# Will this change to a Trainium2 kernel pass its check?

The kernel runs 3 model parts in a row (sdxl, openelm, qwen317) on the 8 cores of one Trainium2 chip. It is written with Tile and Bass and kept as a source tree under src/, which a build step joins into one file. The check builds it, runs it in the instruction-level simulator with the race detector on, and compares the outputs with a reference. The source before the change passes.

## The change

~~~diff
--- a/src/main.py
+++ b/src/main.py
@@ -45,12 +45,12 @@
         stream.go("e_down", "q_down", hold=["rsR"])
         hand_over.run(k)
         e_qkv.exchange(k)
-        hand_over.send_out(k)
-        stream.go("q_gate0", "q_gate1", hold=["kvR"])
-        hand_over.store_out(k)
+        stream.go("q_gate0", hold=["kvR"])
         e_attn.run(k)
         e_ffn.gather(k)
-        stream.go("q_up0", "q_up1", hold=["e_hR"])
+        hand_over.send_out(k)
+        stream.go("q_gate1", "q_up0", "q_up1", hold=["e_hR"])
+        hand_over.store_out(k)
         e_ffn.run(k)
         e_ffn.exchange(k)
         q_intake.run(k)
--- a/src/openelm/ffn.py
+++ b/src/openelm/ffn.py
@@ -45,7 +45,7 @@
     t = k.t
     with section(k, "openelm_ffn") as s:
         s.act.eng.preload_act_table(Act.Silu)
-        warm(s, 12, 3, 1)
+        warm(s, 10, 3, 1)
         clear(s, t["y1R"])
         banks = Banks(s)
         down(s, banks, up(s, banks))
@@ -54,7 +54,7 @@
         s.finished(s.dve, t["e_sil"], t["e_hid"], *k.pair)
 def gather(k):
     t = k.t
-    all_gather(k, [(t["e_hR"][:], t["e_hS"][:].rearrange("p k n -> p (k n)"))])
+    all_gather(k, [(t["e_hR"][:], t["e_hS"][:].rearrange("p k n -> p (k n)"))], block=True)
 def exchange(k):
     t = k.t
     scatter_sums(k, t["e_rsR"], [t["e_rsS0"], t["e_rsS1"]], 4)
--- a/src/openelm/plan.py
+++ b/src/openelm/plan.py
@@ -16,7 +16,7 @@
     ("kvR", 139776, [128, 3, 256], BF16, "e_kv", "e_attn"),
     ("e_hR", 150528, [128, 8, 384], BF16, "e_ag", "e_ffn"),
     ("e_rsR", 156672, [128, 8, 384], BF16, "e_rs", "q_in"),
-    ("y1R", 166912, [128, 8, 384], BF16, "e_ffn", "q_sum"),
+    ("y1R", 61440, [128, 8, 384], BF16, "e_ffn", "q_sum"),
     ("ste", 132352, [128, 32], F32, "e_in", "q_in"),
     ("e_xn", 177152, [128, 384], BF16, "e_in", "e_attn"),
     ("e_hT", 178176, [128, 12, 32], BF16, "e_in", "e_in"),
--- a/src/openelm/qkv.py
+++ b/src/openelm/qkv.py
@@ -62,5 +62,5 @@
 def exchange(k):
     t = k.t
     send(k, [(t["kvR"][:].rearrange("p j (r e) -> p j r e", r=8), t["e_kvS"][:].rearrange("p (j e) -> p j e", j=3), "repeat",
-              "R p j e -> S p j R e", {})], [t["kvR"][:]], block=True)
+              "R p j e -> S p j R e", {})], [t["kvR"][:]])
 
--- a/src/sdxl/attn.py
+++ b/src/sdxl/attn.py
@@ -53,6 +53,7 @@
     def mix(self, i):
         s, t, m = self.s, self.s.k.t, SLOTS[i]
         heads = range(2 * i, 2 * i + m // 64)
+        warm(s, 2, 3, 1)
         for hd in heads:
             s.pe.wait(*self.put[hd])
         mp = s.k.pair[2 + i // 2][:, i % 2, 0:256]
--- a/src/sdxl/cross_kv.py
+++ b/src/sdxl/cross_kv.py
@@ -2,10 +2,17 @@
 from src.common.exchange import all_gather
 from src.common.fold import add_row, halves
 from src.common.order import section
+def spread(s, i, pair):
+    n, lane = add_row(s, pair, s.k.t["rows6"][:, 2 + i, :], alone=True), (s.dve, s.act)[i % 2]
+    lane.wait(s.pe, n)
+    out, src = halves(s.k.t["norm4"][:, i, :]), pair[:, :, 0:320]
+    return lane, lane.did(lane.eng.tensor_copy(out, src) if lane is s.dve else lane.eng.copy(out, src))
 def run(k):
     t = k.t
     with section(k, "cross_kv") as s:
         pe, act, dve = s.pe, s.act, s.dve
+        spread(s, 0, k.pair[0])
+        spread(s, 1, k.pair[1])
         put = []
         for half in range(2):
             ps = k.pair[3][:, half, :].bitcast(BF16).rearrange("p (k n) -> p k n", k=8)
@@ -16,23 +23,19 @@
             lane, out = (act, dve)[half], t["memT"][:, 8 * half:8 * half + 8, :]
             lane.wait(pe, n)
             put.append((lane, lane.did(lane.eng.tensor_copy(out, ps) if half else lane.eng.copy(out, ps))))
+        free = spread(s, 2, k.pair[2])
+        pe.wait(*put[1])
+        spread(s, 3, k.pair[3])
+        pe.wait(*free)
         ps = k.pair[2][:, 0, 0:320].rearrange("p (a n) -> p a n", a=2)
         for kk in range(16):
             pe.wait(*put[kk // 8])
             inst = pe.eng.matmul(ps, t["memT"][:, kk, :], t["s_wckv"][:, :, kk, :], start=kk == 0, stop=kk == 15)
-        n = pe.did(inst)
-        act.wait(pe, n)
+        act.wait(pe, pe.did(inst))
         act.did(act.eng.copy(t["ckvS"][:, :], k.pair[2][:, 0, 0:320]))
-        for i in range(4):
-            n, lane = add_row(s, k.pair[i % 2], t["rows6"][:, 2 + i, :], alone=True), (dve, act)[i % 2]
-            lane.wait(pe, n)
-            out, src = halves(t["norm4"][:, i, :]), k.pair[i % 2][:, :, 0:320]
-            n = lane.did(lane.eng.tensor_copy(out, src) if lane is dve else lane.eng.copy(out, src))
-            if i < 2:
-                pe.wait(lane, n)
         s.finished(pe, t["mem"], t["memT"], t["s_wckv"], t["ident"], t["rows6"], t["lanes2"])
-        s.finished(act, t["memT"], t["ckvS"], t["norm4"], k.pair[3], k.pair[2], k.pair[1])
-        s.finished(dve, t["memT"], t["norm4"], k.pair[3], k.pair[0])
+        s.finished(act, t["memT"], t["ckvS"], t["norm4"], k.pair[1], k.pair[2], k.pair[3])
+        s.finished(dve, t["memT"], t["norm4"], k.pair[0], k.pair[2], k.pair[3])
 def exchange(k):
     t = k.t
     all_gather(k, [(t["ckR"][:], t["ckvS"][:, 0:160]), (t["cvR"][:], t["ckvS"][:, 160:320])])
--- a/src/sdxl/ffn.py
+++ b/src/sdxl/ffn.py
@@ -60,7 +60,7 @@
     t = k.t
     with section(k, "sdxl_ffn") as s:
         s.act.eng.preload_act_table(Act.Gelu_apprx_tanh)
-        warm(s, 18, 3, 1)
+        warm(s, 11, 3, 1)
         clear(s, t["y0R"])
         make_orders(s)
         tables.make(s)
--- a/src/sdxl/plan.py
+++ b/src/sdxl/plan.py
@@ -23,7 +23,7 @@
     ("h3Ra", 146432, [128, 8, 320], BF16, "s_ag", "s_ffn"),
     ("h3Rb", 151552, [128, 8, 320], BF16, "s_ag", "s_ffn"),
     ("rsR", 156672, [128, 8, 640], BF16, "s_rs", "e_in"),
-    ("y0R", 166912, [128, 8, 640], BF16, "s_ffn", "e_ag"),
+    ("y0R", 166912, [128, 8, 640], BF16, "s_ffn", "e_ffn"),
     *((f"x{j}", 156672 + 2560 * j, [128, 1280], BF16, "setup", "s_self") for j in range(2)),
     *((f"xn{j}", 161792 + 2560 * j, [128, 1280], BF16, "s_self", "s_self") for j in range(2)),
     ("junk", 146432, [128, 1280], BF16, "s_self", "s_self"),
@@ -56,6 +56,6 @@
     ("hid", 187392, [128, 5, 512], BF16, "s_ffn", "s_ffn"),
     ("gel", 192512, [128, 2, 512], BF16, "s_ffn", "s_ffn"),
     *((f"rsS{m}", 194560 + 2560 * m, [128, 1280], BF16, "s_ffn", "s_rs") for m in range(4)),
-    ("y0", 204800, [128, 640], BF16, "e_in", "e_ag"),
+    ("y0", 204800, [128, 640], BF16, "e_in", "e_ffn"),
 ]
 
~~~

## Review

Nothing has been printed beyond the diff. The first hunk in src/main.py moves hand_over.send_out and hand_over.store_out, and shifts q_gate1 into the later stream.go call of q_up0 and q_up1. What is the full order of sections around these lines, and where do cross_kv, e_attn and q_intake stand in it?

~~~text
$ cat -n src/main.py | sed -n '1,80p'
1	from src.common import consts, setup
2	from src.common.kernel import Kernel
3	from src.common.order import section
4	from src.common.stream import Stream
5	from src.openelm import attn as e_attn, ffn as e_ffn, hand_over, loads as e_loads, plan as e_plan, qkv as e_qkv, tables
6	from src.qwen317 import ffn as q_ffn, intake as q_intake, loads as q_loads, plan as q_plan
7	from src.sdxl import attn, cross_kv, ffn, loads as s_loads, plan as s_plan, qkv, rows
8	STEPS = ["setup", "s_self", "s_ckv", "s_mix", "s_oproj", "s_cq", "s_rows", "s_ag", "s_ffn", "s_rs", "e_in", "e_kv", "e_attn", "e_ag", "e_ffn", "e_rs",
9	         "q_in", "q_ag", "q_ffn", "q_rs", "q_sum", "end"]
10	ALL8, FOUR = ("core_a", "core_b", "hbm"), ("core_a", "core_b")
11	def input_shard_spec():
12	    spec = {n: (None, FOUR) for n in ("sdxl_w_q", "sdxl_w_k", "sdxl_w_v")}
13	    for n in ("sdxl_w_ck", "sdxl_w_cv", "sdxl_w_gate", "sdxl_w_up", "openelm_w_gate", "openelm_w_up", "qwen317_w_gate", "qwen317_w_up"):
14	        spec[n] = (None, ALL8)
15	    for n in ("sdxl_w_down", "openelm_w_down", "qwen317_w_down"):
16	        spec[n] = (ALL8, None)
17	    return spec | {"sdxl_b_gate": (ALL8,), "sdxl_b_up": (ALL8,)}
18	def tile_stack_sdxl_openelm_qwen317_kernel(tc, ins, outs):
19	    k = Kernel(tc, ins, outs, STEPS)
20	    t = k.t
21	    for table in (consts.REGIONS, s_plan.REGIONS, e_plan.REGIONS, q_plan.REGIONS):
22	        t.place_all(table)
23	    stream = Stream(k, s_loads.loads(k) | e_loads.loads(k) | q_loads.loads(k))
24	    with tc.manual_schedule():
25	        stream.go("x", "qkv")
26	        stream.go("mem", "wo", "wcq")
27	        setup.load_first(k)
28	        with section(k, "constants") as s:
29	            consts.make(s)
30	        qkv.run(k)
31	        qkv.exchange(k)
32	        setup.load(k)
33	        attn.run(k)
34	        attn.exchange(k)
35	        cross_kv.run(k)
36	        cross_kv.exchange(k)
37	        stream.go("wco", "gate", "up", hold=["mixR", "ckR", "cvR"])
38	        rows.run(k)
39	        ffn.gather(k)
40	        setup.burst(k, "small_tables", k.pool, tables.small_loads(k))
41	        stream.go("down", "e_qkv", "e_wo", "e_up", hold=["h3Ra", "h3Rb"])
42	        ffn.run(k)
43	        ffn.exchange(k)
44	        hand_over.finish(k)
45	        stream.go("e_down", "q_down", hold=["rsR"])
46	        hand_over.run(k)
47	        e_qkv.exchange(k)
48	        hand_over.send_out(k)
49	        stream.go("q_gate0", "q_gate1", hold=["kvR"])
50	        hand_over.store_out(k)
51	        e_attn.run(k)
52	        e_ffn.gather(k)
53	        stream.go("q_up0", "q_up1", hold=["e_hR"])
54	        e_ffn.run(k)
55	        e_ffn.exchange(k)
56	        q_intake.run(k)
57	        q_ffn.gather(k)
58	        q_intake.send_out(k)
59	        q_intake.store_out(k)
60	        q_ffn.run(k)
61	        q_ffn.exchange(k)
62	        q_ffn.finish(k)
~~~

The order shows cross_kv.run at line 35 between attn.exchange and cross_kv.exchange, and e_attn.run and e_ffn.gather after the store. In the new cross_kv, pe waits put[1] before the add_row into pair[3], while put[0] belongs to act. What do the transposes at lines 10 to 18 wait for before the change?

~~~text
$ cat -n src/sdxl/cross_kv.py | sed -n '1,40p'
1	from src.common.arena import BF16
2	from src.common.exchange import all_gather
3	from src.common.fold import add_row, halves
4	from src.common.order import section
5	def run(k):
6	    t = k.t
7	    with section(k, "cross_kv") as s:
8	        pe, act, dve = s.pe, s.act, s.dve
9	        put = []
10	        for half in range(2):
11	            ps = k.pair[3][:, half, :].bitcast(BF16).rearrange("p (k n) -> p k n", k=8)
12	            for i in range(8):
13	                kk = 8 * half + i
14	                inst = pe.eng.transpose(ps[:, i, :], t["mem"][:, 128 * kk:128 * kk + 128], t["ident"][:, :])
15	            n = pe.did(inst)
16	            lane, out = (act, dve)[half], t["memT"][:, 8 * half:8 * half + 8, :]
17	            lane.wait(pe, n)
18	            put.append((lane, lane.did(lane.eng.tensor_copy(out, ps) if half else lane.eng.copy(out, ps))))
19	        ps = k.pair[2][:, 0, 0:320].rearrange("p (a n) -> p a n", a=2)
20	        for kk in range(16):
21	            pe.wait(*put[kk // 8])
22	            inst = pe.eng.matmul(ps, t["memT"][:, kk, :], t["s_wckv"][:, :, kk, :], start=kk == 0, stop=kk == 15)
23	        n = pe.did(inst)
24	        act.wait(pe, n)
25	        act.did(act.eng.copy(t["ckvS"][:, :], k.pair[2][:, 0, 0:320]))
26	        for i in range(4):
27	            n, lane = add_row(s, k.pair[i % 2], t["rows6"][:, 2 + i, :], alone=True), (dve, act)[i % 2]
28	            lane.wait(pe, n)
29	            out, src = halves(t["norm4"][:, i, :]), k.pair[i % 2][:, :, 0:320]
30	            n = lane.did(lane.eng.tensor_copy(out, src) if lane is dve else lane.eng.copy(out, src))
31	            if i < 2:
32	                pe.wait(lane, n)
33	        s.finished(pe, t["mem"], t["memT"], t["s_wckv"], t["ident"], t["rows6"], t["lanes2"])
34	        s.finished(act, t["memT"], t["ckvS"], t["norm4"], k.pair[3], k.pair[2], k.pair[1])
35	        s.finished(dve, t["memT"], t["norm4"], k.pair[3], k.pair[0])
36	def exchange(k):
37	    t = k.t
38	    all_gather(k, [(t["ckR"][:], t["ckvS"][:, 0:160]), (t["cvR"][:], t["ckvS"][:, 160:320])])
~~~

Lines 10 to 18 show put[0] as an act copy of half 0 of k.pair[3] and put[1] as a dve copy of half 1; no wait on put[0] precedes the new pair[3] add_row in the diff. What do add_row and halves, imported at line 3, write, and do they wait for anything?

~~~text
$ cat -n src/common/fold.py | sed -n '1,60p'
1	from src.common.arena import BF16
2	from src.common.kernel import Act, Alu
3	from src.common.warm import warm
4	EPS_LN, EPS_RMS = 1e-5, 1e-6
5	def halves(ap):
6	    return ap.rearrange("p (a n) -> p a n", a=2)
7	def start_from(s, pair, resid, ident, bias):
8	    for b in range(2):
9	        s.pe.eng.matmul(pair[:, b, 0:320], ident[:, :], resid[:, 320 * b:320 * b + 320], start=True, stop=False)
10	    add_row(s, pair, bias)
11	def add_row(s, pair, row, alone=False):
12	    for b in range(2):
13	        inst = s.pe.eng.matmul(pair[:, b, 0:320], s.k.t["lanes2"][:, :], row[:, 320 * b:320 * b + 320], start=alone, stop=alone)
14	    return s.pe.did(inst)
15	def project(s, pair, lhs, w, steps, first=True):
16	    pe = s.pe
17	    for i in steps:
18	        for b in range(2):
19	            for c in range(2):
20	                col = 640 * c + 320 * b
21	                inst = pe.eng.matmul(pair[64 * c:64 * c + 64, b, 0:320], lhs(i), w(i)[:, col:col + 320],
22	                                     start=first and i == steps[0], stop=i == steps[-1])
23	    return pe.did(inst)
24	def layer_norm(s, pair, n, gain, bias, xg, xn, st, small, spare):
25	    k, pe, act, dve = s.k, s.pe, s.act, s.dve
26	    bn, mom, tot = st[:, 0:12].rearrange("p (a b) -> p a b", b=6), st[:, 12:14], st[:, 14:18]
27	    warm(s, 5, *spare)
28	    dve.wait(pe, n)
29	    for b in range(2):
30	        m = dve.did(dve.eng.bn_stats(out=bn[:, b, :], in_=pair[:, b, 0:320]))
31	    dve.wait(dve, m)
32	    dve.wait(dve, dve.did(dve.eng.bn_aggr(out=mom, in_=bn)))
33	    m = dve.did(dve.eng.scalar_tensor_tensor(out=mom[:, 1:2], in0=mom[:, 0:1], scalar=mom[:, 0:1], in1=mom[:, 1:2], op0=Alu.mult, op1=Alu.add))
34	    pe.wait(dve, m)
35	    m = pe.did(pe.eng.matmul(small[:, 0:2], k.t["pair2"][:, :], mom, start=True, stop=True))
36	    warm(s, 6, *spare)
37	    dve.wait(pe, m)
38	    dve.wait(dve, dve.did(dve.eng.tensor_copy(tot[:, 0:2], small[:, 0:2])))
39	    m = dve.did(dve.eng.scalar_tensor_tensor(out=tot[:, 2:3], in0=tot[:, 0:1], scalar=tot[:, 0:1], in1=tot[:, 1:2], op0=Alu.mult, op1=Alu.subtract))
40	    act.wait(dve, m)
41	    r = tot[:, 3:4]
42	    act.wait(act, act.did(act.eng.activation(r, tot[:, 2:3], Act.Ln, scale=-1.0, bias=k.eps[EPS_LN])))
43	    a = act.did(act.eng.activation(r, r, Act.Exp, scale=-0.5))
44	    dve.wait(dve, dve.did(dve.eng.scalar_tensor_tensor(out=halves(xg[:]), in0=pair[:, :, 0:320], scalar=tot[:, 0:1], in1=halves(gain), op0=Alu.subtract, op1=Alu.mult)))
45	    dve.wait(act, a)
46	    return dve.did(dve.eng.scalar_tensor_tensor(out=xn[:], in0=xg[:], scalar=r, in1=bias, op0=Alu.mult, op1=Alu.add))
47	def turn(s, xn, n, out, bank):
48	    k, pe, dve = s.k, s.pe, s.dve
49	    ps = bank.bitcast(BF16)[:, 0:640].rearrange("p (j n) -> p j n", j=5)
50	    pe.wait(dve, n)
51	    for j in range(5):
52	        inst = pe.eng.transpose(ps[:, j, :], xn[:, 128 * j:128 * j + 128], k.t["ident"][:, :])
53	    dve.wait(pe, pe.did(inst))
54	    return dve.did(dve.eng.tensor_copy(out[:].rearrange("p (c j) n -> p j c n", c=2), ps.rearrange("p j (c n) -> p j c n", c=2)))
~~~

src/sdxl/cross_kv.py imports section at line 4 from src/common/order and calls did, wait and finished at lines 15, 17 and 33, among others. How do wait and did count, and does an engine wait cover another engine's earlier work?

~~~text
$ cat -n src/common/order.py | sed -n '1,70p'
1	from contextlib import contextmanager
2	class Lane:
3	    def __init__(self, name, eng, sem):
4	        self.name, self.eng, self.sem = name, eng, sem
5	        self.start()
6	    def start(self):
7	        self.n, self.seen = 0, {}
8	    def did(self, inst):
9	        inst.then_inc(self.sem, 1)
10	        self.n += 1
11	        return self.n
12	    def wait(self, lane, n=None):
13	        n = lane.n if n is None else n
14	        if self.seen.get(lane.name, 0) < n:
15	            self.eng.wait_ge(lane.sem, n)
16	            self.seen[lane.name] = n
17	class Section:
18	    def __init__(self, k, done):
19	        self.k, self.done, self.last = k, done, []
20	        self.pe, self.act, self.dve, self.pool = (k.lanes[n] for n in ("pe", "act", "dve", "pool"))
21	        for lane in k.lanes.values():
22	            lane.start()
23	    def ready(self, lane, n, *tensors):
24	        self.done.setdefault((lane.sem, n), []).extend(t[:] for t in tensors)
25	    def finished(self, lane, *tensors):
26	        self.last.append((lane, tensors))
27	    def close(self):
28	        for lane, tensors in self.last:
29	            self.ready(lane, lane.n, *tensors)
30	@contextmanager
31	def section(k, name):
32	    done = {}
33	    with k.tc.tile_critical(name=name, done=done):
34	        s = Section(k, done)
35	        yield s
36	        s.close()
~~~

fold.py lines 11 to 14 write columns 0:320 of both halves with no wait, and order.py lines 12 to 16 wait on one named lane. Hazards: pair[3] half 0 (put[0], act); y1R bytes at 61440; longer y0 and y0R; warm in mix; block flags; queue order. Which places in docs describe race detection?

~~~text
$ grep -rnE '(?i)(data race|race detector|happens.before|vector.?clock|semaphore race)' docs
(nothing)
~~~

The diff adds warm(s, 2, 3, 1) to mix in src/sdxl/attn.py, before the waits on self.put. Which PSUM banks do the mix and its surrounding score and put steps hold there, and which engine reads bank 1 of k.pair[3] while the added warm may write it?

~~~text
$ cat -n src/sdxl/attn.py | sed -n '1,80p'
1	from src.common.arena import BF16
2	from src.common.consts import make_pairs
3	from src.common.exchange import send
4	from src.common.kernel import Act, Alu, AX
5	from src.common.order import section
6	from src.common.warm import warm
7	from src.sdxl.qkv import SLOTS
8	class Heads:
9	    def __init__(self, s):
10	        self.s = s
11	        self.exp, self.norm, self.turned, self.put = {}, {}, {}, {}
12	    def cols(self, u):
13	        st = self.s.k.t["st2"]
14	        return st[:, 3 * u:3 * u + 1], st[:, 3 * u + 1:3 * u + 2], st[:, 3 * u + 2:3 * u + 3]
15	    def scores(self, u):
16	        s, t = self.s, self.s.k.t
17	        hd, j = u // 2, u % 2
18	        i, rows = hd // 2, slice(64 * (hd % 2), 64 * (hd % 2) + 64)
19	        ps, (nmax, tot, _) = s.k.pair[0][:, u % 2, :], self.cols(u)
20	        if u > 1:
21	            s.pe.wait(*self.exp[u - 2])
22	        for half, keys in enumerate((t["kTo"], t["kTr"])):
23	            inst = s.pe.eng.matmul(ps[:, 256 * half:256 * half + 256], t["qT"][rows, i, 128 * j:128 * j + 128], keys[rows, i, :], start=True, stop=True)
24	        s.dve.wait(s.pe, s.pe.did(inst))
25	        n = s.dve.did(s.dve.eng.tensor_reduce(out=nmax, in_=ps, axis=AX.X, op=Alu.max, negate=True))
26	        s.act.wait(s.dve, n)
27	        if u >= 4:
28	            s.act.wait(s.pe, self.turned[u - 4])
29	        self.exp[u] = (s.act, s.act.did(s.act.eng.activation(t["P"][:, u % 4, :], ps, Act.Exp, bias=nmax, accum_out=tot)))
30	    def normalize(self, u):
31	        s, dve = self.s, self.s.dve
32	        _, tot, inv = self.cols(u)
33	        P = s.k.t["P"][:, u % 4, :]
34	        dve.wait(*self.exp[u])
35	        dve.wait(dve, dve.did(dve.eng.reciprocal(inv, tot)))
36	        self.norm[u] = dve.did(dve.eng.tensor_scalar(out=P, in0=P, scalar1=inv, scalar2=None, op0=Alu.mult))
37	    def turn(self, u):
38	        s, t, hd, j = self.s, self.s.k.t, u // 2, u % 2
39	        pt = s.k.pair[1][:, hd % 2, :].bitcast(BF16).rearrange("p (k n) -> p k n", k=4)
40	        s.pe.wait(s.dve, self.norm[u])
41	        if hd >= 2:
42	            s.pe.wait(*self.put[hd - 2])
43	        for kt in range(4):
44	            inst = s.pe.eng.transpose(pt[:, kt, 128 * j:128 * j + 128], t["P"][:, u % 4, 128 * kt:128 * kt + 128], t["ident"][:, :])
45	        self.turned[u] = s.pe.did(inst)
46	        if j:
47	            lane = s.dve if hd % 2 else s.act
48	            lane.wait(s.pe, self.turned[u])
49	            if hd >= 2:
50	                lane.wait(s.pe, self.mixed)
51	            out = t["PT"][:, hd % 2]
52	            self.put[hd] = (lane, lane.did(lane.eng.tensor_copy(out, pt) if hd % 2 else lane.eng.copy(out, pt)))
53	    def mix(self, i):
54	        s, t, m = self.s, self.s.k.t, SLOTS[i]
55	        heads = range(2 * i, 2 * i + m // 64)
56	        for hd in heads:
57	            s.pe.wait(*self.put[hd])
58	        mp = s.k.pair[2 + i // 2][:, i % 2, 0:256]
59	        for kt in range(4):
60	            v = (t["vo"], t["vr"])[kt // 2][:, kt % 2, :]
61	            for hd in heads:
62	                p = 64 * (hd % 2)
63	                inst = s.pe.eng.matmul(mp[p:p + 64, :], v[:, 64 * hd:64 * hd + 64], t["PT"][:, hd % 2, kt, :], start=kt == 0, stop=kt == 3)
64	        self.mixed = s.pe.did(inst)
65	        s.act.wait(s.pe, self.mixed)
66	        s.act.did(s.act.eng.copy(t["mixS"][0:m, :, i, :], mp[0:m, :].rearrange("p (r u) -> p r u", u=32)))
67	def run(k):
68	    t = k.t
69	    with section(k, "attn") as s:
70	        make_pairs(s)
71	        heads = Heads(s)
72	        heads.scores(0)
73	        heads.scores(1)
74	        warm(s, 8, 3, 1)
75	        heads.normalize(0)
76	        for u in range(2, 10):
77	            heads.scores(u)
78	            warm(s, 1 + u % 2, 3, 1)
79	            heads.normalize(u - 1)
80	            heads.turn(u - 2)
~~~

The diff moves y1R to offset 61440 and extends y0R and y0 to e_ffn. Which regions in src/ have offsets between 55000 and 69999 or between 166912 and 177151 or are computed from such a base, and until which step do they live?

~~~text
$ grep -rnE ', (5[0-9]{4}|6[0-9]{4}|4[0-9]{4}|3[0-9]{4}|16[6-9][0-9]{3}|17[0-7][0-9]{3}|20[0-9]{4})( \+ [0-9a-z *]+)?, \[|class Arena|def place' src
src/sdxl/plan.py:8:    ("s_wcq", 60160, [128, 10, 1280], BF16, "setup", "s_cq"),
src/sdxl/plan.py:16:    ("rows6", 166912, [2, 6, 640], BF16, "setup", "s_rows"),
src/sdxl/plan.py:26:    ("y0R", 166912, [128, 8, 640], BF16, "s_ffn", "e_ag"),
src/sdxl/plan.py:32:    ("hT", 177152, [128, 10, 256], BF16, "s_self", "s_self"),
src/sdxl/plan.py:40:    ("mixS", 202752, [128, 8, 3, 32], BF16, "setup", "s_ckv"),
src/sdxl/plan.py:41:    ("xr", 204800, [128, 640], BF16, "setup", "s_oproj"),
src/sdxl/plan.py:54:    ("f_xn", 177152, [128, 640], BF16, "s_rows", "s_rows"),
src/sdxl/plan.py:59:    ("y0", 204800, [128, 640], BF16, "e_in", "e_ag"),
src/qwen317/plan.py:9:    ("y2R", 53248, [128, 4, 512], BF16, "q_sum", "end"),
src/qwen317/plan.py:10:    ("q_xn", 177152, [128, 512], BF16, "q_in", "q_in"),
src/qwen317/plan.py:17:    ("y2", 201728, [64, 512], BF16, "q_sum", "end"),
src/common/arena.py:5:class Arena:
src/common/arena.py:11:    def place(self, name, offset, shape, dtype, first, last):
src/common/arena.py:23:    def place_all(self, table):
src/common/consts.py:5:def places(group):
src/common/consts.py:18:    ("vstage0", 209152, [5, 512], BF16, "setup", "s_self"),
src/common/consts.py:19:    ("vstage1", 206080, [5, 1536], BF16, "setup", "s_rows"),
src/openelm/plan.py:4:    ("e_wkv", 44032, [128, 2, 12, 192], BF16, "s_ag", "e_in"),
src/openelm/plan.py:5:    ("e_wo", 53248, [128, 6, 1536], BF16, "s_ag", "e_attn"),
src/openelm/plan.py:9:    ("e_tab", 207360, [96, 4, 5, 32], F32, "s_ffn", "e_in"),
src/openelm/plan.py:10:    ("e_mask", 209920, [128, 256], BF16, "s_ffn", "e_attn"),
src/openelm/plan.py:15:    ("e_ik", 206080, [128, 256], BF16, "s_ffn", "s_ffn"),
src/openelm/plan.py:19:    ("y1R", 166912, [128, 8, 384], BF16, "e_ffn", "q_sum"),
src/openelm/plan.py:21:    ("e_xn", 177152, [128, 384], BF16, "e_in", "e_attn"),
src/openelm/plan.py:37:    ("y1", 200704, [128, 384], BF16, "q_in", "q_ag"),
src/build.py:181:    def place(name):
~~~

attn.py line 58 keeps mixes in banks picked from k.pair[2 + i // 2][:, i % 2], and run lines 74 and 78 already warm 3, 1; e_wo at 53248 ends at e_attn, before y1R starts. The grep in docs printed no line. Which plan entries in src/ live through e_ag, e_ffn or later, near 61440, 166912 and 204800?

~~~text
$ grep -rnE '\[.*\], [A-Z0-9]+, "\w+", "(e_ag|e_ffn|e_rs|q_\w+|end)"\)' src
src/sdxl/plan.py:15:    ("resid", 133376, [128, 640], F32, "s_oproj", "end"),
src/sdxl/plan.py:26:    ("y0R", 166912, [128, 8, 640], BF16, "s_ffn", "e_ag"),
src/sdxl/plan.py:59:    ("y0", 204800, [128, 640], BF16, "e_in", "e_ag"),
src/qwen317/plan.py:3:    ("q_wg", 0, [128, 16, 768], BF16, "s_rs", "q_ffn"),
src/qwen317/plan.py:4:    ("q_wu", 24576, [128, 16, 768], BF16, "e_kv", "q_ffn"),
src/qwen317/plan.py:5:    ("q_wdn", 105472, [128, 6, 2048], BF16, "s_rs", "q_ffn"),
src/qwen317/plan.py:6:    ("pickQ", 211136, [128, 64], F32, "s_ffn", "q_sum"),
src/qwen317/plan.py:7:    ("q_hR", 147456, [128, 8, 192], BF16, "q_ag", "q_ffn"),
src/qwen317/plan.py:8:    ("q_rsR", 156672, [64, 8, 512], BF16, "q_rs", "q_sum"),
src/qwen317/plan.py:9:    ("y2R", 53248, [128, 4, 512], BF16, "q_sum", "end"),
src/qwen317/plan.py:10:    ("q_xn", 177152, [128, 512], BF16, "q_in", "q_in"),
src/qwen317/plan.py:11:    ("q_hS", 178176, [128, 12, 16], BF16, "q_in", "q_ag"),
src/qwen317/plan.py:12:    ("q_hT", 179200, [128, 16, 128], BF16, "q_ffn", "q_ffn"),
src/qwen317/plan.py:13:    ("q_sil", 183296, [128, 2, 384], BF16, "q_ffn", "q_ffn"),
src/qwen317/plan.py:14:    ("q_hn", 184832, [128, 768], BF16, "q_ffn", "q_ffn"),
src/qwen317/plan.py:15:    ("q_hid", 187392, [128, 6, 128], BF16, "q_ffn", "q_ffn"),
src/qwen317/plan.py:16:    *((f"q_rsS{n}", 194560 + 1024 * n, [128, 512], BF16, "q_ffn", "q_rs") for n in range(4)),
src/qwen317/plan.py:17:    ("y2", 201728, [64, 512], BF16, "q_sum", "end"),
src/common/consts.py:13:    ("ident", 130048, [128, 128], BF16, "setup", "end"),
src/common/consts.py:14:    ("pair2", 130560, [128, 128], F32, "setup", "end"),
src/common/consts.py:15:    ("pair4", 131072, [128, 128], F32, "setup", "end"),
src/common/consts.py:17:    ("vecs1", 131680, [128, 50], F32, "s_rows", "end"),
src/common/consts.py:20:    ("epsc", 211904, [128, 2], F32, "setup", "end"),
src/common/consts.py:22:    ("identf", 211968, [128, 128], F32, "setup", "end"),
src/openelm/plan.py:6:    ("e_wg", 71680, [128, 12, 448], BF16, "s_ag", "e_ffn"),
src/openelm/plan.py:7:    ("e_wu", 82432, [128, 12, 448], BF16, "s_ag", "e_ffn"),
src/openelm/plan.py:8:    ("e_wdn", 93184, [112, 4, 1536], BF16, "s_rs", "e_ffn"),
src/openelm/plan.py:11:    ("permE", 210432, [128, 128], BF16, "setup", "q_in"),
src/openelm/plan.py:17:    ("e_hR", 150528, [128, 8, 384], BF16, "e_ag", "e_ffn"),
src/openelm/plan.py:18:    ("e_rsR", 156672, [128, 8, 384], BF16, "e_rs", "q_in"),
src/openelm/plan.py:19:    ("y1R", 166912, [128, 8, 384], BF16, "e_ffn", "q_sum"),
src/openelm/plan.py:20:    ("ste", 132352, [128, 32], F32, "e_in", "q_in"),
src/openelm/plan.py:33:    ("e_hS", 189440, [128, 12, 32], BF16, "e_attn", "e_ag"),
src/openelm/plan.py:34:    ("e_hid", 190208, [112, 4, 256], BF16, "e_ffn", "e_ffn"),
src/openelm/plan.py:35:    ("e_sil", 192512, [112, 2, 256], BF16, "e_ffn", "e_ffn"),
src/openelm/plan.py:36:    *((f"e_rsS{m}", 194560 + 3072 * m, [128, 1536], BF16, "e_ffn", "e_rs") for m in range(2)),
src/openelm/plan.py:37:    ("y1", 200704, [128, 384], BF16, "q_in", "q_ag"),
~~~

The diff drops block=True from the send in src/openelm/qkv.py and adds it to all_gather in src/openelm/ffn.py; cross_kv.py line 2 imports all_gather and attn.py line 3 imports send from src/common/exchange. What do send and all_gather do with block, and which arrivals release the readers?

~~~text
$ cat -n src/common/exchange.py | sed -n '1,75p'
1	from src.common.peers import arms, route
2	ALL = [list(range(8))]
3	def send(k, sends, acquire, block=False):
4	    with k.tc.collective(replica_groups=ALL, shared_outs=acquire, sems=1) as cc:
5	        (recv,) = cc.sems
6	        inc = 0
7	        for dst, src, kind, pattern, sizes in sends:
8	            inc += cc.remote_dma_broadcast_einops(dst, src, remote_sem=recv, sizes=sizes or None, **{kind: pattern})
9	        cc.wait_inc(recv, inc, acquire=acquire, block_collective=block)
10	def all_gather(k, pairs, block=False, apart=False):
11	    if apart:
12	        with k.tc.collective(replica_groups=ALL, shared_outs=[dst for dst, _ in pairs], sems=len(pairs)) as cc:
13	            counts = [cc.remote_dma_broadcast_einops(dst, src, remote_sem=recv, repeat="R p f -> S p R f") for recv, (dst, src) in zip(cc.sems, pairs)]
14	            for recv, count, (dst, _) in zip(cc.sems, counts, pairs):
15	                cc.wait_inc(recv, count, acquire=[dst])
16	        return
17	    send(k, [(dst, src, "repeat", "R p f -> S p R f", {}) for dst, src in pairs], [dst for dst, _ in pairs], block)
18	def scatter_sums(k, dst, tiles, parts):
19	    rows = 16 * parts
20	    sends = [(dst[rows * m:rows * m + rows].rearrange_multi_partition("(c t) r f -> c t r f", c=parts), src[:], "rearrange",
21	              "R (S t) (c f) -> S c t R f", dict(c=parts)) for m, src in enumerate(tiles)]
22	    send(k, sends, [dst[:]])
23	def to_sibling(k, name, pairs):
24	    with k.tc.collective(replica_groups=ALL, shared_outs=[dst[:] for dst, _ in pairs], sems=len(pairs), stream=name) as cc:
25	        for rank, arm in arms(k):
26	            keywords, engines = route(arm, rank, rank ^ 1)
27	            for recv, (dst, src) in zip(cc.sems, pairs):
28	                cc.remote_dma(dst[:], src[:], remote_sem=recv, **keywords)
29	            for recv, (dst, _) in zip(cc.sems, pairs):
30	                cc.wait_inc(recv, engines, acquire=[dst[:]])
~~~

main.py lines 48 and 50 call hand_over.send_out and store_out, which the diff moves past e_attn.run and e_ffn.gather, with y0 and y0R now lasting to e_ffn. Which engines and queues do those two functions use, and which tiles do they read or write?

~~~text
$ cat -n src/openelm/hand_over.py | sed -n '1,75p'
1	from src.common.kernel import Act
2	from src.common.order import section
3	from src.common.outputs import to_rank_zero
4	from src.openelm import qkv
5	from src.openelm.rows import intake
6	from src.sdxl import ffn
7	def finish(k):
8	    t = k.t
9	    with section(k, "sdxl_sum") as s:
10	        s.act.eng.preload_act_table_set("natural_log_exp_and_others")
11	        ffn.finish(s)
12	        s.finished(s.pe, k.pair[2], t["ident"], t["rsR"], t["identf"], t["permS"], t["resid"], t["lanes2"], t["row_down"])
13	        s.finished(s.act, t["y0"], k.pair[3])
14	        s.finished(s.dve, t["y0"], k.pair[3])
15	def run(k):
16	    t = k.t
17	    with section(k, "sdxl_to_openelm") as s:
18	        n = qkv.project(s, intake(s))
19	        qkv.turn(s, qkv.rotate(s, n))
20	        s.finished(s.pe, *(t[x] for x in ("ident", "pair4", "y0", "e_hT", "e_wq", "e_wkv", "e_rot", "e_xn", "ste")), *k.pair)
21	        s.finished(s.act, *(t[x] for x in ("e_xn", "ste", "epsc", "e_q5")), *k.pair)
22	        s.finished(s.dve, *(t[x] for x in ("e_xn", "ste", "vecs1", "e_hT", "resid", "e_q5", "e_rot", "e_sq", "e_tmp", "e_tab", "e_qT")), *k.pair)
23	        s.finished(s.pool, *(t[x] for x in ("e_q5", "e_tmp", "e_tab")))
24	def send_out(k):
25	    to_rank_zero(k, "y0", k.t["y0R"], k.t["y0"])
26	def store_out(k):
27	    t = k.t
28	    out = k.outs[0].rearrange("(h r u) (c f) -> c h u r f", h=2, r=8, c=2)
29	    for c in range(2):
30	        for h in range(2):
31	            rows = slice(64 * c + 32 * h, 64 * c + 32 * h + 32)
32	            k.sp.dma_start(out=out[c, h, :, 1:8], in_=t["y0R"][rows, 1:8])
33	            k.sp.dma_start(out=out[c, h, :, 0], in_=t["y0"][rows])
~~~

Offsets: y1R is 61440 + 8*384*2 = 67584, clear of q_wu (24576 + 16*768*2 = 49152), y2R (53248 + 4*512*2 = 57344) and e_wg at 71680. exchange.py line 9 only forwards block; blocking remains unanswered. How do lib sources describe block_collective and race detection?

~~~text
$ grep -rnE '(?i)block_collective|detect_race|race_detect|data race|happens.before|\brace\b|races' lib/concourse
(library or docs, not printed)
~~~

hand_over.py lines 24 to 33 send y0 into y0R through to_rank_zero and store on k.sp. Open hazards: release of e_wo before the clear of y1R, and what orders the moved send and store. Which lines name e_wo, y1R, y0R, to_rank_zero, clear and the tiles' placement?

~~~text
$ grep -rnE '"e_wo"|"y1R"|"y0R"|def to_rank_zero|to_sibling|def clear|memset|memzero|norm4|remote_dma\(|cc\.wait_inc|release|def go|hold' src
src/main.py:37:        stream.go("wco", "gate", "up", hold=["mixR", "ckR", "cvR"])
src/main.py:41:        stream.go("down", "e_qkv", "e_wo", "e_up", hold=["h3Ra", "h3Rb"])
src/main.py:45:        stream.go("e_down", "q_down", hold=["rsR"])
src/main.py:49:        stream.go("q_gate0", "q_gate1", hold=["kvR"])
src/main.py:53:        stream.go("q_up0", "q_up1", hold=["e_hR"])
src/sdxl/cross_kv.py:29:            out, src = halves(t["norm4"][:, i, :]), k.pair[i % 2][:, :, 0:320]
src/sdxl/cross_kv.py:34:        s.finished(act, t["memT"], t["ckvS"], t["norm4"], k.pair[3], k.pair[2], k.pair[1])
src/sdxl/cross_kv.py:35:        s.finished(dve, t["memT"], t["norm4"], k.pair[3], k.pair[0])
src/sdxl/rows.py:9:    n = layer_norm(s, k.pair[0], n, t["norm4"][:, 2 * i, :], t["norm4"][:, 2 * i + 1, :], t["xg"], xn, t["stl"], k.pair[1][:, 0, :], (3, 0))
src/sdxl/rows.py:30:        s.finished(s.dve, *(t[x] for x in ("resid", "norm4", "xg", "vecs1", "h2T", "cq", "cqT", "ckT", "stc", "stl", "cP", "cPT", "cmT", "c_xn", "f_xn")), *k.pair)
src/sdxl/plan.py:18:    ("norm4", 161792, [128, 4, 640], BF16, "s_ckv", "s_rows"),
src/sdxl/plan.py:26:    ("y0R", 166912, [128, 8, 640], BF16, "s_ffn", "e_ag"),
src/sdxl/ffn.py:64:        clear(s, t["y0R"])
src/sdxl/qkv.py:1:from src.common.exchange import to_sibling
src/sdxl/qkv.py:23:        pool.did(pool.eng.memset(t["kTo"][64:128, 2, :], 0.0))
src/sdxl/qkv.py:47:    to_sibling(k, "siblings", [(t["kTr"], t["kTo"]), (t["vr"], t["vo"])])
src/qwen317/intake.py:28:    to_rank_zero(k, "y1", k.t["y1R"], k.t["y1"])
src/qwen317/intake.py:35:            k.sp.dma_start(out=out[q, h, :, 1:8], in_=t["y1R"][rows, 1:8])
src/common/outputs.py:3:def clear(s, *buffers):
src/common/outputs.py:5:        s.pool.did(s.pool.eng.memset(buffer[:], 0.0))
src/common/outputs.py:7:def to_rank_zero(k, name, dst, src):
src/common/outputs.py:12:                cc.remote_dma(dst[:, rank, :], src[:], remote_sem=recv, **route(arm, rank, 0)[0])
src/common/outputs.py:15:                cc.wait_inc(recv, sum(route(arm, 0, r)[1] for r in range(1, 8)), acquire=[dst[:]])
src/common/stream.py:22:    def go(self, *steps, hold=()):
src/common/stream.py:25:            for name in hold:
src/common/stream.py:28:            done[last].extend(k.t[name][:] for name in hold)
src/common/consts.py:28:    n = pool.did(pool.eng.memset(identf[:, :], 1.0))
src/common/consts.py:31:        pool.did(pool.eng.memset(s.k.eps[e], e))
src/common/consts.py:36:    pool.did(pool.eng.memset(t["mixS"][:], 0.0))
src/common/consts.py:38:    n = pool.did(pool.eng.memset(lanes[:], 1.0))
src/common/exchange.py:9:        cc.wait_inc(recv, inc, acquire=acquire, block_collective=block)
src/common/exchange.py:15:                cc.wait_inc(recv, count, acquire=[dst])
src/common/exchange.py:23:def to_sibling(k, name, pairs):
src/common/exchange.py:28:                cc.remote_dma(dst[:], src[:], remote_sem=recv, **keywords)
src/common/exchange.py:30:                cc.wait_inc(recv, engines, acquire=[dst[:]])
src/openelm/attn.py:54:            inst = pe.eng.matmul(p[32 * q:32 * q + 32, :], t["e_mT"][:, i, :], t["e_wo"][:, i, 384 * q:384 * q + 384], start=False, stop=i == 5)
src/openelm/attn.py:63:        s.finished(s.pe, *(t[x] for x in ("e_qT", "kvR", "ident", "identf", "pair4", "e_mask", "e_v", "e_P", "e_PT", "e_mT", "e_wo", "resid", "e_xn", "ste")), *k.pair)
src/openelm/hand_over.py:25:    to_rank_zero(k, "y0", k.t["y0R"], k.t["y0"])
src/openelm/hand_over.py:32:            k.sp.dma_start(out=out[c, h, :, 1:8], in_=t["y0R"][rows, 1:8])
src/openelm/plan.py:5:    ("e_wo", 53248, [128, 6, 1536], BF16, "s_ag", "e_attn"),
(43 lines in all)
~~~

The last result showed e_wo in the pe finished list (src/openelm/attn.py line 63) and where clear and to_rank_zero lie; blocking semantics and the race rule were not shown. Offsets leave y1R free of live neighbours. The put[0] hazard in cross_kv stays, with no wait printed that closes it. Does the changed kernel's check report a race there?

## Verdict

1. The change moves the norm4 broadcasts in cross_kv to pairs 0 to 3, moves the y0 send and store, moves y1R, lengthens y0 and y0R, swaps block flags and alters warms.
2. y1R covers 61440 to 61440 + 8*384*2 = 67584. e_wo overlaps it but ends at e_attn, with pe finishing it (openelm/attn.py line 63); q_wu ends at 49152, y2R at 57344, and e_wg starts at 71680. y0R ends at 166912 + 8*640*2 = 177152, where e_xn begins; y0 (204800) lies above y1 and e_rsS. These placements close.
3. The added warm names 3, 1, as lines 74 and 78 of sdxl/attn.py already do; mix 2 uses bank 0 of pair[3].
4. The effects of the moved send and store and of the block flags remain open; they likely alter only timing.
5. Before, pairs 0 and 1 alone took add_row, after the matmuls that waited put[0] and put[1]. Now add_row writes columns 0:320 of both halves of pair[3] (fold.py lines 11 to 14). Half 0 is read by the act copy put[0], half 1 by the dve copy put[1]. Before that write pe waits put[1] and not put[0]; the wait for put[0] comes later, in the matmul loop. The second transposes and dve copies wait for no act step of this section, and order.py lines 12 to 16 add a wait on just the named lane.
6. This weighs most: pe may overwrite half 0 while act still reads it. Likely outcome: a data race in PSUM.

Forecast: data race.

## The check

~~~text
tile_stack_sdxl_openelm_qwen317.py: 35 modules, 1489 lines
E   concourse.bass_interp.WorkerRaceCondition: Worker process crashed during simulation: 1 (exit code 1), 2 (exit code 1), 3 (exit code 1), 4 (exit code 1), 5 (exit code 1), 6 (exit code 1), 7 (exit code 1), 8 (exit code 1)
E   Worker 1 raised bass_rust.PsumBankConflict: PSUM bank conflict (core 0): PE WRITE(pair3) and the earlier Activation READ(pair3) both use PSUM bank 6, partitions 0-31, and nothing orders them: the earlier instruction is Activation instruction #35 and engine PE is only synchronized with Activation instructions through #33. Two engines may not access one 2048-byte PSUM bank within the same 32-partition quadrant at the same time, reads included and whether or not their bytes overlap (here partitions 0-127 on Activation and 0-127 on PE): the bank is one single-ported RAM per partition and the hardware does not arbitrate. On trn2 the NEFF runs to completion and NRT reports TRAINIUM_NC_ERROR_TYPE_PSUM_COLLISION (NRT_EXEC_COMPLETED_WITH_ERR, code 1004), a colliding read can return corrupted data and a colliding Activation or DVE write is mostly dropped; measured for every pairing of a PE write, an Activation read or write and a DVE read or write in one block, clean across quadrants and across banks. Order the two with a semaphore wait, or put them on different banks. (neuron-cc's schedul
E   Prior Instruction I-1794 : ACT TensorCopy wait:S[lane_pe]>=41 out=[dt.bfloat16@timed_kernel/memT_153_set:[[2048, 128], [1, 1024]]] in=[dt.bfloat16@pair3_set:[[2048, 128], [1, 1024]]]  update:S[lane_act]++1 layer=timed_kernel
E   Current Instruction I-1810 :  PE Matmult wait:S[lane_dve]>=53 out=[dt.float32@pair3_set:[[1024, 128], [1, 320]]] in=[dt.bfloat16@timed_kernel/rows6_124_set+3200:[[3840, 2], [1, 320]], dt.bfloat16@timed_kernel/lanes2_109_set:[[128, 2], [1, 128]]] start_tensor_calc=True stop_tensor_calc=True tile_size=(32, 128) tile_position=(0, 0)  layer=timed_kernel
E   Prior READ AP: PhysicalAccessPattern(ap=[[2048, 128], [1, 1024]], offset=0, dtype=dt.bfloat16, dynamic_ap_info=None, memref='pair3', memsetref='pair3_set', shape_register=None, bass_ap=None)
E   Current WRITE AP: PhysicalAccessPattern(ap=[[1024, 128], [1, 320]], offset=0, dtype=dt.float32, dynamic_ap_info=None, memref='pair3', memsetref='pair3_set', shape_register=None, bass_ap=None)
E   Prior Instruction Traceback:
E     File "test_sim_stack_sdxl_openelm_qwen317.py", line 1161, in test_tile_stack_sdxl_openelm_qwen317
E       _rtest()
E     File "test_sim_stack_sdxl_openelm_qwen317.py", line 867, in test_tile_stack_sdxl_openelm_qwen317
E       _ret = tile_stack_sdxl_openelm_qwen317_kernel(tc, ins, outs)
E     File "src/main.py:35, in tile_stack_sdxl_openelm_qwen317_kernel
E       sdxl_cross_kv__run(k)
E     File "src/sdxl/cross_kv.py:25, in sdxl_cross_kv__run
E       put.append((lane, lane.did(lane.eng.tensor_copy(out, ps) if half else lane.eng.copy(out, ps))))
E   Current Instruction Traceback:
E     File "test_sim_stack_sdxl_openelm_qwen317.py", line 1161, in test_tile_stack_sdxl_openelm_qwen317
E       _rtest()
E     File "test_sim_stack_sdxl_openelm_qwen317.py", line 867, in test_tile_stack_sdxl_openelm_qwen317
E       _ret = tile_stack_sdxl_openelm_qwen317_kernel(tc, ins, outs)
E     File "src/main.py:35, in tile_stack_sdxl_openelm_qwen317_kernel
E       sdxl_cross_kv__run(k)
E     File "src/sdxl/cross_kv.py:28, in sdxl_cross_kv__run
E       sdxl_cross_kv__spread(s, 3, k.pair[3])
E     File "src/sdxl/cross_kv.py:6, in sdxl_cross_kv__spread
E       n, lane = common_fold__add_row(s, pair, s.k.t["rows6"][:, 2 + i, :], alone=True), (s.dve, s.act)[i % 2]
E     File "src/common/fold.py:13, in common_fold__add_row
E       inst = s.pe.eng.matmul(pair[:, b, 0:320], s.k.t["lanes2"][:, :], row[:, 320 * b:320 * b + 320], start=alone, stop=alone)
E   (The other workers' errors are in this exception's `raised`, and on stderr.)
1 failed
~~~

## Finding the cause

The check answered yes: a PsumBankConflict, inside WorkerRaceCondition, between the act copy at cross_kv.py line 25 and the PE matmul of spread at line 28, with PE synchronized with act only through #33. Where do the waits stand in the changed file, and which act steps precede that copy?

~~~text
$ cat -n src/sdxl/cross_kv.py | sed -n '1,42p'
1	from src.common.arena import BF16
2	from src.common.exchange import all_gather
3	from src.common.fold import add_row, halves
4	from src.common.order import section
5	def spread(s, i, pair):
6	    n, lane = add_row(s, pair, s.k.t["rows6"][:, 2 + i, :], alone=True), (s.dve, s.act)[i % 2]
7	    lane.wait(s.pe, n)
8	    out, src = halves(s.k.t["norm4"][:, i, :]), pair[:, :, 0:320]
9	    return lane, lane.did(lane.eng.tensor_copy(out, src) if lane is s.dve else lane.eng.copy(out, src))
10	def run(k):
11	    t = k.t
12	    with section(k, "cross_kv") as s:
13	        pe, act, dve = s.pe, s.act, s.dve
14	        spread(s, 0, k.pair[0])
15	        spread(s, 1, k.pair[1])
16	        put = []
17	        for half in range(2):
18	            ps = k.pair[3][:, half, :].bitcast(BF16).rearrange("p (k n) -> p k n", k=8)
19	            for i in range(8):
20	                kk = 8 * half + i
21	                inst = pe.eng.transpose(ps[:, i, :], t["mem"][:, 128 * kk:128 * kk + 128], t["ident"][:, :])
22	            n = pe.did(inst)
23	            lane, out = (act, dve)[half], t["memT"][:, 8 * half:8 * half + 8, :]
24	            lane.wait(pe, n)
25	            put.append((lane, lane.did(lane.eng.tensor_copy(out, ps) if half else lane.eng.copy(out, ps))))
26	        free = spread(s, 2, k.pair[2])
27	        pe.wait(*put[1])
28	        spread(s, 3, k.pair[3])
29	        pe.wait(*free)
30	        ps = k.pair[2][:, 0, 0:320].rearrange("p (a n) -> p a n", a=2)
31	        for kk in range(16):
32	            pe.wait(*put[kk // 8])
33	            inst = pe.eng.matmul(ps, t["memT"][:, kk, :], t["s_wckv"][:, :, kk, :], start=kk == 0, stop=kk == 15)
34	        act.wait(pe, pe.did(inst))
35	        act.did(act.eng.copy(t["ckvS"][:, :], k.pair[2][:, 0, 0:320]))
36	        s.finished(pe, t["mem"], t["memT"], t["s_wckv"], t["ident"], t["rows6"], t["lanes2"])
37	        s.finished(act, t["memT"], t["ckvS"], t["norm4"], k.pair[1], k.pair[2], k.pair[3])
38	        s.finished(dve, t["memT"], t["norm4"], k.pair[0], k.pair[2], k.pair[3])
39	def exchange(k):
40	    t = k.t
41	    all_gather(k, [(t["ckR"][:], t["ckvS"][:, 0:160]), (t["cvR"][:], t["ckvS"][:, 160:320])])
~~~

Only the act copy of spread 1 at line 15 precedes put[0] on act in this section, and line 27 names put[1] alone, so put[0] is unwaited until line 32. Is the patched kernel free of this conflict, and does the check show another fault behind it?

The message names bank 6, pair3: the PE matmul at offset 0 from add_row (fold.py line 13), called by spread(s, 3, k.pair[3]) at cross_kv.py line 28, and the earlier act copy at line 25. In the half loop, put[0] is the act copy of half 0 of k.pair[3] into memT and put[1] the dve copy of half 1. add_row writes both halves. The line added by the change, pe.wait(*put[1]) at line 27, makes PE wait for dve alone; Lane.wait (order.py lines 12 to 16) adds one wait on the one named lane. The wait for put[0] stands at line 32, behind the write. PE was ordered after act through #33, and the copy is act #35. Before the change no add_row wrote pair[3] in this section.

~~~diff
--- a/src/sdxl/cross_kv.py
+++ b/src/sdxl/cross_kv.py
@@ -24,6 +24,7 @@
             lane.wait(pe, n)
             put.append((lane, lane.did(lane.eng.tensor_copy(out, ps) if half else lane.eng.copy(out, ps))))
         free = spread(s, 2, k.pair[2])
+        pe.wait(*put[0])
         pe.wait(*put[1])
         spread(s, 3, k.pair[3])
         pe.wait(*free)
~~~

The bank 6 conflict should disappear, since PE now waits for the act copy and the dve copy before writing pair[3]. The check likely passes; the block flags and the moved y0 send and store were not fully read, so a later fault there remains possible.

~~~text
tile_stack_sdxl_openelm_qwen317.py: 35 modules, 1490 lines
Relative error of output 0 in the simulator: 4.828e-03
Relative error of output 1 in the simulator: 6.177e-03
Relative error of output 2 in the simulator: 7.318e-03
1 passed
~~~

## Why

In the changed src/sdxl/cross_kv.py, spread(s, 3, k.pair[3]) at line 28 makes PE write columns 0:320 of both halves of pair[3] through add_row. Half 0 is read by the act copy put[0], half 1 by the dve copy put[1], both issued at line 25. Line 27 waits for put[1] alone; the wait for put[0] stands at line 32, behind the write. The check reported a PsumBankConflict on bank 6: PE was synchronized with act through #33, while the copy was #35. The sole edit added pe.wait(*put[0]) before line 27, and the check passed with the rest of the change in place.

In cross_kv, the add_row into pair[3] failed with only the dve copy waited for and passed with both copies waited for; the source before the change put no add_row into pair[3] there.

Read before the verdict: src/main.py:1-80, src/sdxl/cross_kv.py:1-40, src/common/fold.py:1-60, src/common/order.py:1-70, src/sdxl/attn.py:1-80, src/common/exchange.py:1-75, src/openelm/hand_over.py:1-75.
